# Will this change to a Trainium2 kernel pass its check?

The kernel runs 4 model parts in a row (lintf, samvit, mingru, tinystar) on the 8 cores of one Trainium2 chip. It is written with Tile and Bass and kept as a source tree under src/, which a build step joins into one file. The check builds it, runs it in the instruction-level simulator with the race detector on, and compares the outputs with a reference. The source before the change passes.

## The change

~~~diff
--- a/src/lintf/mlp.py
+++ b/src/lintf/mlp.py
@@ -9,7 +9,7 @@
 from src.common.warm import pace, spin
 from src.lintf import config as C
 from src.lintf.mix import ALL, RESIDUAL
-PARTS = (4, 1)
+PARTS = (4, 5)
 def norm(p, x1, gap):
     t, cols, bank = p.t, p.t("l.cols"), p.bank[RESIDUAL]
     root = statistics(p, bank.ap, [ALL], t("stat"), t("mean"), t("root")[:, 0:1], C.EPS, x1)
@@ -48,10 +48,11 @@
     def gelu(self):
         for bank, tiles, m in self.ups:
             self.hid += gelu(self.p, self.p.t("l.rest"), self.p.bank[bank], tiles, self.p.t("l.cols"), C.BIAS_UP, m)
-    def down(self, half):
+    def down(self, quarter):
         p, part = self.p, self.p.bank[PARTS[1]]
-        steps = [(p.t("l.rest")[:, j, :], p.t("l.down")[:, j, :], self.hid[j], p.stream.mark(f"l.down{half}")) for j in range(4 * half, 4 * half + 4)]
-        return chain(p, part.ap, steps, None if half else part.free, part="next" if half else "first")
+        tiles = range(2 * quarter, 2 * quarter + 2)
+        steps = [(p.t("l.rest")[:, j, :], p.t("l.down")[:, j, :], self.hid[j], p.stream.mark(f"l.down{j // 4}")) for j in tiles]
+        return chain(p, part.ap, steps, None if quarter else part.free, part="next" if quarter else "first")
 def stage(p, x1, gap, behind):
     t, bank = p.t, p.bank[RESIDUAL]
     spin(p, 2, 2)
--- a/src/mingru/windows.py
+++ b/src/mingru/windows.py
@@ -13,12 +13,13 @@
     t, cols = p.t, p.t("m.cols")
     m = columns(p, cols[:, 0 : C.SHIFTED], [(t("m.tall"), [slice(0, 128)]), (t("m.wide"), FOUR)], 2, p.stream.mark("m.vec"), p.act)
     return p.pool.after(m).tensor_scalar(cols[:, C.SHIFTED : C.SHIFTED + 1], cols[:, C.BIAS_F : C.BIAS_F + 1], C.SHIFT, 0.5, ALU.add, ALU.mult)
-def stage(p, folds, ready, halves):
+def stage(p, folds, ready, halves, gap):
     t, bank = p.t, p.bank[0]
     out = view(bank, 4, C.ROWS)
     for k, s in enumerate(FOUR):
         lane = p.pe.after(folds, halves, bank.free)
         m = (lane if k == 3 else lane.quiet).matmul(out[:, k, :], t("s.halves0")[:, s], t("m.fold")[:, 0 : C.ROWS], start=True, stop=True)
+    gap()
     bank.free = x = p.dve.after(m).tensor_copy(t("m.xq"), out)
     sq = p.dve.after(x).tensor_tensor(t("m.sq"), t("m.xq"), t("m.xq"), ALU.mult)
     gain = t("m.cols")[:, C.GAIN_A : C.GAIN_A + 8 : 2]
--- a/src/schedule.py
+++ b/src/schedule.py
@@ -67,22 +67,23 @@
             halves, tails = s_mlp.stage(p, heads, rest)
             p.stream.through("m.wo", after=halves.here)
             ready = m_windows.ahead(p)
-            piece = m_windows.stage(p, folds, ready, halves.there)
+            piece = m_windows.stage(p, folds, ready, halves.there, lambda: rest.down(0))
+            rest.down(1)
             p.act.engine.preload_act_table(FN.Silu)
             pieces = exchange.gather(p, "pieces", t("m.pieces"), t("m.piece").rearrange("p k r -> p (k r)"), piece)
             p.stream.through("m.up", after=pieces.here)
             y1 = m_windows.rows(p, tails.there)
             t_query.ahead(p)
             p.dve.after(p.stream.mark("t.vec")).tensor_scalar(t("t.eighth"), t("t.rows")[0:2, :], 0.125, None, ALU.mult)
-            rest.down(0)
-            t_keys.turn(p, range(0, 5), (4, 5, 6, 7))
+            rest.down(2)
+            t_keys.turn(p, range(0, 4), (6, 7))
             g = m_scan.stage(p, pieces, ready)
             norm.roots(p)
             trail = exchange.scatter(p, "trail", t("m.gT"), t("m.g"), g)
             p.stream.through("m.down", after=trail.here)
             m_mlp.early(p, y1)
-            part = rest.down(1)
-            t_keys.turn(p, range(5, 12), (3, 4, 5, 6))
+            part = rest.down(3)
+            t_keys.turn(p, range(4, 12), (3, 4, 1, 2))
             t_query.empty(p)
             y2, q1 = m_mlp.stage(p, trail, lambda: l_mlp.share(p, 1, side, part))
             norm.roots(p)
--- a/src/tinystar/attend.py
+++ b/src/tinystar/attend.py
@@ -57,18 +57,18 @@
 def stage(p, q, k, hT, gap):
     groups = range(C.GROUPS)
     raw = [scores(p, g, q, k) for g in groups]
-    v = new_rows(p, hT)
-    gap()
-    new = new_values(p, v)
     tops = [highest(p, g, raw[g]) for g in groups]
     marks = [raised(p, g, tops[g]) for g in groups]
-    kept = [keep_values(p, part) for part in new]
+    v = new_rows(p, hT)
     by_keys = [weights(p, 0, marks[0])]
     for g in groups:
         if g < 2:
             by_keys.append(weights(p, g + 1, marks[g + 1]))
         values(p, g, by_keys[g], None, range(5))
+        if g == 0:
+            kept = [keep_values(p, part) for part in new_values(p, v)]
     for g in groups:
         m = values(p, g, None, kept, (5,))
+    gap()
     return collected(p, m, p.dve.after(marks[-1]).reciprocal(p.t("t.inv"), p.t("t.tot")))
 
--- a/src/tinystar/keys.py
+++ b/src/tinystar/keys.py
@@ -1,16 +1,17 @@
 from src.common.turn import bf16
 def turn(p, seqs, banks):
-    t = p.t
-    ready = double(p, seqs)
-    for n, b in enumerate(seqs):
-        bank = p.bank[banks[n % len(banks)]]
-        dst = bf16(bank)[:, 0:384]
-        for i in range(3):
-            lane = p.pe.after(ready, p.stream.mark(f"t.kn{b // 4}"), bank.free)
-            src = t("t.kn")[:, b, 2 * i : 2 * i + 2, :].rearrange("p j e -> p (j e)")
-            m = (lane if i == 2 else lane.quiet).transpose(dst[:, i * 128 : i * 128 + 128], src, t("ident"))
-        out = t("t.kT")[:, b, :, :].rearrange("p i n -> p (i n)")
-        bank.free = p.dve.after(m).tensor_copy(out, dst) if n % 2 else p.act.after(m).copy(out, dst)
+    t, ready = p.t, double(p, seqs)
+    for n in range(0, len(seqs), 2):
+        pair = seqs[n : n + 2]
+        bank = p.bank[banks[n // 2 % len(banks)]]
+        dst = bf16(bank)[:, 0 : 384 * len(pair)]
+        for c, b in enumerate(pair):
+            for i in range(3):
+                lane = p.pe.after(ready, p.stream.mark(f"t.kn{b // 4}"), bank.free)
+                src, at = t("t.kn")[:, b, 2 * i : 2 * i + 2, :].rearrange("p j e -> p (j e)"), 384 * c + 128 * i
+                m = (lane if b == pair[-1] and i == 2 else lane.quiet).transpose(dst[:, at : at + 128], src, t("ident"))
+        out = t("t.kT")[:, pair[0] : pair[-1] + 1, :, :].rearrange("p b i n -> p (b i n)")
+        bank.free = p.dve.after(m).tensor_copy(out, dst) if n // 2 % 2 else p.act.after(m).copy(out, dst)
 def double(p, seqs):
     t, s = p.t, slice(seqs[0], seqs[-1] + 1)
     landed = p.stream.mark(*[f"t.kn{m}" for m in range(seqs[0] // 4, seqs[-1] // 4 + 1)])
~~~

## Review

The change moves PSUM banks, matmul order and value steps. Which files make up src/, so that the bank, semaphore and stream code can be located?

~~~text
$ wc -l src/*
    1 src/NAME
  206 src/build.py
   51 src/common/arena.py
   22 src/common/consts.py
    9 src/common/elu.py
   74 src/common/exchange.py
   25 src/common/gelu.py
    8 src/common/isa.py
   38 src/common/lanes.py
   16 src/common/mm.py
   32 src/common/norm.py
    3 src/common/outputs.py
   45 src/common/program.py
   23 src/common/slots.py
   63 src/common/stream.py
   60 src/common/thin.py
   20 src/common/turn.py
   42 src/common/vectors.py
   12 src/common/warm.py
   51 src/lintf/attend.py
   10 src/lintf/config.py
   22 src/lintf/loads.py
   58 src/lintf/mix.py
   75 src/lintf/mlp.py
   45 src/lintf/plan.py
   18 src/main.py
    9 src/mingru/config.py
    9 src/mingru/loads.py
   54 src/mingru/mlp.py
   47 src/mingru/plan.py
   22 src/mingru/scan.py
   32 src/mingru/windows.py
   58 src/samvit/attend.py
   13 src/samvit/config.py
   25 src/samvit/loads.py
   61 src/samvit/mlp.py
   46 src/samvit/plan.py
   48 src/samvit/scores.py
  110 src/schedule.py
   73 src/tinystar/attend.py
   11 src/tinystar/config.py
   17 src/tinystar/keys.py
   45 src/tinystar/loads.py
   36 src/tinystar/mlp.py
   60 src/tinystar/plan.py
   69 src/tinystar/query.py
   13 src/tinystar/residual.py
    7 src/tinystar/total.py
 1894 total
~~~

The listing showed 1894 lines, with src/schedule.py at 110 lines. In what order does src/schedule.py call the stages around rest.down, t_keys.turn and the attention of tinystar?

~~~text
$ cat -n src/schedule.py | sed -n '31,110p'
31	    m_small, gates, m_wo, m_mlp_weights = m_loads.batches(p)
32	    t_small, keys, values, t_first, t_late = t_loads.batches(p, core)
33	    for small in (s_small, m_small, t_small):
34	        p.stream.park(small)
35	    for batches in (s_weights, gates, keys, m_wo, m_mlp_weights, t_first, values, t_late):
36	        p.stream.add(batches)
37	def run(tc, ins, outs):
38	    with ExitStack() as stack, tc.manual_schedule():
39	        p = Program(tc, ins, outs, PLAN, stack)
40	        t, nc = p.t, p.nc
41	        p.stream.add(l_loads.batches(p))
42	        side = nc.vector.snap(nc.vector.partition_id() // 4)
43	        p.gathered = slots.gathered(p)
44	        with p.section("stack"):
45	            p.stream.through("l.rows2")
46	            core = nc.sync.partition_id()
47	            fill(p, core)
48	            norm.roots(p)
49	            consts.make(p)
50	            nc.gpsimd.remote_dma_hostgen_rebase()
51	            k, mine = l_attend.stage(p)
52	            states = exchange.gather(p, "states", t("l.states"), t("l.mine").rearrange("p j f -> p (j f)"), mine)
53	            s_attend.empty(p)
54	            p.stream.unpark("s.vec", "s.rows")
55	            p.stream.through("l.down1", after=states.here)
56	            part, rest = l_mlp.stage(p, l_mix.stage(p, k, states), lambda: s_attend.ahead(p), lambda: s_attend.prepare(p))
57	            norm.roots(p)
58	            send = l_mlp.share(p, 0, side, part)
59	            (rows,) = exchange.swap(p, send)
60	            p.stream.through("s.up2", after=rows.here)
61	            qk, v = s_attend.stage(p, l_mlp.output(p, 0, [rows.there, send[-1]]))
62	            folds = m_windows.prepare(p)
63	            mT = s_scores.stage(p, qk, v)
64	            (heads,) = exchange.swap(p, ("heads", t("s.other"), t("s.mT").rearrange("p j r -> p (j r)"), mT))
65	            p.stream.through("t.kn1", after=heads.here)
66	            s_mlp.early(p, mT)
67	            halves, tails = s_mlp.stage(p, heads, rest)
68	            p.stream.through("m.wo", after=halves.here)
69	            ready = m_windows.ahead(p)
70	            piece = m_windows.stage(p, folds, ready, halves.there)
71	            p.act.engine.preload_act_table(FN.Silu)
72	            pieces = exchange.gather(p, "pieces", t("m.pieces"), t("m.piece").rearrange("p k r -> p (k r)"), piece)
73	            p.stream.through("m.up", after=pieces.here)
74	            y1 = m_windows.rows(p, tails.there)
75	            t_query.ahead(p)
76	            p.dve.after(p.stream.mark("t.vec")).tensor_scalar(t("t.eighth"), t("t.rows")[0:2, :], 0.125, None, ALU.mult)
77	            rest.down(0)
78	            t_keys.turn(p, range(0, 5), (4, 5, 6, 7))
79	            g = m_scan.stage(p, pieces, ready)
80	            norm.roots(p)
81	            trail = exchange.scatter(p, "trail", t("m.gT"), t("m.g"), g)
82	            p.stream.through("m.down", after=trail.here)
83	            m_mlp.early(p, y1)
84	            part = rest.down(1)
85	            t_keys.turn(p, range(5, 12), (3, 4, 5, 6))
86	            t_query.empty(p)
87	            y2, q1 = m_mlp.stage(p, trail, lambda: l_mlp.share(p, 1, side, part))
88	            norm.roots(p)
89	            q, k, hT = t_query.stage(p, y2)
90	            outs = [(slots.by_fours(p.gathered[name]), lambda rank, name=name: t("m." + name)) for name in ("y1", "y2")]
91	            mT = t_attend.stage(p, q, k, hT, lambda: exchange.to_first(p, "y1y2", outs, [y1, m_mlp.output(p)]))
92	            h2 = t_mlp.project(p, mT)
93	            y0 = l_mlp.output(p, 1, q1)
94	            h2s = exchange.gather(p, "h2s", t("t.h2s"), t("t.h2T").rearrange("p k r -> p (k r)"), h2)
95	            own = lambda rank: t("l.y")[:, 1 - rank // 4, :]
96	            exchange.to_first(p, "y0", [(slots.by_rank(p.gathered["y0"]), own)], y0)
97	            for name in p.gathered:
98	                p.foreign.append((h2s.here.sem, h2s.here.count, p.gathered[name]))
99	            t_mlp.rows(p)
100	            warm.spin(p, 6, 2)
101	            part = t_mlp.stage(p, h2s)
102	            shares = exchange.scatter(p, "shares", t("t.shares"), t("t.part"), part, "R p (S c) -> S p R c")
103	            exchange.gather(p, "all", t("t.all"), t("t.y"), t_total.stage(p, shares))
104	        with tc.If(core == 0):
105	            outputs.copy(p, p.outs[1], p.gathered["y1"], 4)
106	            n = 8 * m_config.CRIT
107	            outputs.copy(p, p.outs[2][m_config.LENGTH - n :, :], p.gathered["y2"][:n, :], 3)
108	            outputs.copy(p, p.outs[2][: m_config.LENGTH - n, :], p.gathered["y2"][n:, :], 7)
109	            outputs.copy(p, p.outs[0], p.gathered["y0"], 8)
110	        nc.scalar.dma_start(out=p.outs[3], in_=t("t.all").rearrange("p s c -> p (s c)"))
~~~

src/schedule.py lines 56 to 102 gave the stage order: down(0) and down(1) stand at lines 77 and 84, with turn at 78 and 85. What do src/lintf/mlp.py lines 1 to 75 do with PARTS, rest, gelu and share?

~~~text
$ cat -n src/lintf/mlp.py | sed -n '1,75p'
1	from concourse import bass
2	from src.common import exchange
3	from src.common.gelu import gelu, up, up_gelu
4	from src.common.isa import ALU, FN
5	from src.common.mm import bias_row, chain
6	from src.common.norm import centred, statistics
7	from src.common.turn import bf16, scaled, turn
8	from src.common.vectors import FOUR, hidden
9	from src.common.warm import pace, spin
10	from src.lintf import config as C
11	from src.lintf.mix import ALL, RESIDUAL
12	PARTS = (4, 1)
13	def norm(p, x1, gap):
14	    t, cols, bank = p.t, p.t("l.cols"), p.bank[RESIDUAL]
15	    root = statistics(p, bank.ap, [ALL], t("stat"), t("mean"), t("root")[:, 0:1], C.EPS, x1)
16	    p.act.engine.preload_act_table(FN.Gelu_apprx_tanh)
17	    gap()
18	    spin(p, 2, 2, after=p.steps[0])
19	    spin(p, 2, 2, after=p.steps[1])
20	    xn = centred(p, t("l.xn"), bank.ap, t("mean"), t("root")[:, 0:1], root)
21	    bank.free = xn
22	    low, high = turn(p, t("l.xn"), (4, 5), (FOUR[0:2], FOUR[2:4]), xn)
23	    marks = []
24	    for lane, b, turned, first in ((p.dve, 4, low, 0), (p.act, 5, high, 2)):
25	        for n in range(2):
26	            k = first + n
27	            m = scaled(p, lane, t("l.h2T")[:, k, :], bf16(p.bank[b])[:, n * 128 : n * 128 + 128],
28	                       C.column(cols, C.NORM_M, k, C.GAIN), C.column(cols, C.NORM_M, k, C.BIAS), turned)
29	        p.bank[b].free = m
30	        marks.append(m)
31	    return marks
32	def rows_of(p, slot):
33	    return p.t("l.h2s")[:, slot, :].rearrange("p (k r) -> p k r", k=4)
34	def product(p, there):
35	    t, part = p.t, p.bank[PARTS[0]]
36	    landed = [p.stream.mark("l.up")] * 2
37	    hid = up_gelu(p, t("l.hid"), rows_of(p, 0), t("l.up"), t("l.cols"), C.BIAS_UP, (0, 1), there, landed, units=hidden(8))
38	    steps = [(t("l.hid")[:, j, :], t("l.down")[:, j, :], hid[j], p.stream.mark(f"l.down{j // 4}")) for j in range(8)]
39	    return chain(p, part.ap, steps, part.free)
40	class Rest:
41	    def __init__(self, p, there):
42	        self.p, self.there, self.ups, self.hid = p, there, [], []
43	    def up(self, half, bank):
44	        p = self.p
45	        tiles = range(4 * half, 4 * half + 4)
46	        m = up(p, p.bank[bank], tiles, 128, rows_of(p, 1), p.t("l.up"), hidden(8), [self.there, p.stream.mark("l.up")])
47	        self.ups.append((bank, tiles, m))
48	    def gelu(self):
49	        for bank, tiles, m in self.ups:
50	            self.hid += gelu(self.p, self.p.t("l.rest"), self.p.bank[bank], tiles, self.p.t("l.cols"), C.BIAS_UP, m)
51	    def down(self, half):
52	        p, part = self.p, self.p.bank[PARTS[1]]
53	        steps = [(p.t("l.rest")[:, j, :], p.t("l.down")[:, j, :], self.hid[j], p.stream.mark(f"l.down{half}")) for j in range(4 * half, 4 * half + 4)]
54	        return chain(p, part.ap, steps, None if half else part.free, part="next" if half else "first")
55	def stage(p, x1, gap, behind):
56	    t, bank = p.t, p.bank[RESIDUAL]
57	    spin(p, 2, 2)
58	    h2 = norm(p, x1, gap)
59	    there, here = exchange.share(p, "h2", [t("l.h2s")[:, k, :] for k in range(2)], t("l.h2T").rearrange("p k r -> p (k r)"), h2)
60	    p.stream.through("s.wk", after=here)
61	    m = chain(p, bank.ap, [bias_row(p, t("l.rows"), C.ROW_DOWN, ALL, 128)], bank.free, part="next")
62	    bank.free = p.residual = p.act.after(m).copy(t("l.x1z")[:, 0, :], bank.ap)
63	    behind()
64	    spin(p, 2, 2)
65	    pace(p, 2, 3, t("l.xn"), h2)
66	    return product(p, there[0]), Rest(p, there[1])
67	def share(p, slot, side, part):
68	    t, bank = p.t, p.bank[PARTS[slot]]
69	    own = 1 - side if slot == 0 else side
70	    residual = t("l.x1z")[:, bass.ds(own, 1), :].rearrange("p a n -> p (a n)")
71	    bank.free = p.dve.after(part, p.residual, p.empty).tensor_tensor(t("l.q")[:, slot, :], bank.ap, residual, ALU.add)
72	    return f"q{slot}", t("l.qfar")[:, slot, :], t("l.q")[:, slot, :], bank.free
73	def output(p, slot, ready):
74	    t, s = p.t, slice(slot, slot + 1)
75	    return p.dve.after(ready).tensor_tensor(t("l.y")[:, s, :], t("l.q")[:, s, :], t("l.qfar")[:, s, :], ALU.add)
~~~

How do after, quiet and the semaphore counts work in src/common/lanes.py?

~~~text
$ cat -n src/common/lanes.py | sed -n '1,38p'
1	EPOCH = [0]
2	class Mark:
3	    def __init__(self, sem, count):
4	        self.sem, self.count, self.epoch = sem, count, EPOCH[0]
5	class Quiet:
6	    def __init__(self, lane):
7	        self.lane = lane
8	    def __getattr__(self, op):
9	        return lambda *args, **how: self.lane.issue(op, False, args, how)
10	class Lane:
11	    def __init__(self, name, engine, sem):
12	        self.name, self.engine, self.sem = name, engine, sem
13	        self.quiet = Quiet(self)
14	        self.begin()
15	    def begin(self):
16	        self.count, self.covered, self.seen, self.touched = 0, True, {}, {}
17	    def after(self, *marks):
18	        for m in marks:
19	            if isinstance(m, (list, tuple)):
20	                self.after(*m)
21	            elif m is not None and m.epoch == EPOCH[0] and self.seen.get(id(m.sem), 0) < m.count:
22	                self.engine.wait_ge(m.sem, m.count)
23	                self.seen[id(m.sem)] = m.count
24	        return self
25	    def issue(self, op, marked, args, how):
26	        for a in (*args, *how.values()):
27	            tensor = getattr(a, "tensor", None)
28	            if tensor is not None and tensor.name not in self.touched:
29	                self.touched[tensor.name] = a
30	        inst = getattr(self.engine, op)(*args, **how)
31	        self.covered = marked
32	        if not marked:
33	            return None
34	        inst.then_inc(self.sem, 1)
35	        self.count += 1
36	        return Mark(self.sem, self.count)
37	    def __getattr__(self, op):
38	        return lambda *args, **how: self.issue(op, True, args, how)
~~~

src/lintf/mlp.py lines 51 to 54 and 67 to 71 showed bank PARTS[1] held open from the first part until share; a bank's free mark becomes a wait through after in src/common/lanes.py, lines 17 to 24. Hazards: bank 5 shared with another live user, stale hid or stream marks, attention order. Which lines of src/mingru name banks?

~~~text
$ grep -rnE 'bank|pairs' src/mingru
src/mingru/windows.py:17:    t, bank = p.t, p.bank[0]
src/mingru/windows.py:18:    out = view(bank, 4, C.ROWS)
src/mingru/windows.py:20:        lane = p.pe.after(folds, halves, bank.free)
src/mingru/windows.py:22:    bank.free = x = p.dve.after(m).tensor_copy(t("m.xq"), out)
src/mingru/windows.py:25:    return rms_norm(p, t("m.piece"), t("m.xq"), t("m.sq"), gain, (t("m.xg"), t("m.root")), C.EPS, p.bank[1], [sq, ready])
src/mingru/windows.py:27:    t, fold, low, high = p.t, p.t("m.fold"), p.bank[2], p.bank[3]
src/mingru/mlp.py:12:    return view(p.bank[RESIDUAL], 4, C.BOTH)[:, :, who * C.ROWS : (who + 1) * C.ROWS]
src/mingru/mlp.py:14:    t, bank = p.t, p.bank[RESIDUAL]
src/mingru/mlp.py:16:    return onto_tiles(p, rows_of(p, 0), steps, [y1, bank.free])
src/mingru/mlp.py:18:    t, rows, bank = p.t, C.ROWS, p.bank[RESIDUAL]
src/mingru/mlp.py:21:    m = turned_product(p, bank, t("m.wo"), steps, rows, 4, [trail.there, p.stream.mark("m.wo")], onto=True, pitch=C.BOTH)
src/mingru/mlp.py:25:    h2 = rms_norm(p, h2T.rearrange("p (k r) -> p k r", k=4), x1, t("m.sq"), gain, (t("m.xg"), t("m.root")), C.EPS, p.bank[0], sq)
src/mingru/mlp.py:36:                m = chain(p, p.bank[b].ap[:, cols], [(w[:, k, tile(HALF * c + n)], both[:, :, k, :]) for k in range(4)], [h2, far.there, p.stream.mark("m.gate", "m.up"), p.bank[b].free])
src/mingru/mlp.py:38:                g = p.act.after(m).activation(t("m.sg")[:, HALF * c : HALF * c + HALF, :], view(p.bank[gb], HALF, C.BOTH), FN.Silu)
src/mingru/mlp.py:39:        hid.append(p.dve.after(m, g).tensor_tensor(t("m.hid")[:, HALF * c : HALF * c + HALF, :], view(p.bank[ub], HALF, C.BOTH), t("m.sg")[:, HALF * c : HALF * c + HALF, :], ALU.mult))
src/mingru/mlp.py:40:        p.bank[gb].free, p.bank[ub].free = g, hid[-1]
src/mingru/mlp.py:42:    m = turned_product(p, bank, t("m.down"), steps, C.BOTH, 4, onto=True)
src/mingru/mlp.py:48:    bank.free = parts[1]
src/mingru/mlp.py:51:    t, bank = p.t, p.bank[1]
src/mingru/mlp.py:52:    m = rows_again(p, bank, t("m.yT"), p.bank[RESIDUAL].free)
src/mingru/mlp.py:53:    bank.free = p.act.after(m).copy(t("m.y2"), bf16(bank, C.ROWS)[:, 0:512])
src/mingru/mlp.py:54:    return bank.free
src/mingru/scan.py:6:    f, u, y = (p.bank[b].ap[:, 0 : C.LENGTH] for b in (4, 5, 6))
src/mingru/scan.py:9:    mf, mu, my = chain(p, f, over(t("m.wf")), [pieces.there, p.stream.mark("m.wf", "m.wu", "m.wy"), [p.bank[b].free for b in (4, 5, 6)]]), chain(p, u, over(t("m.wu"))), chain(p, y, over(t("m.wy")))
src/mingru/scan.py:16:    p.bank[4].free, p.bank[5].free, p.bank[6].free = a, d, s
~~~

The list showed src/mingru/scan.py line 6 using banks 4, 5 and 6, so the new PARTS[1] bank 5 may be overwritten while a sum stays open. What do src/mingru/scan.py lines 1 to 22 write, read and wait for?

~~~text
$ cat -n src/mingru/scan.py | sed -n '1,22p'
1	from src.common.isa import ALU, FN
2	from src.common.mm import chain
3	from src.mingru import config as C
4	def stage(p, pieces, columns_ready):
5	    t, cols = p.t, p.t("m.cols")
6	    f, u, y = (p.bank[b].ap[:, 0 : C.LENGTH] for b in (4, 5, 6))
7	    x = t("m.pieces").rearrange("p r (k m j) -> p k m r j", k=4, j=4)
8	    over = lambda w: [(w[:, k, :], x[:, k, :, :, :]) for k in range(4)]
9	    mf, mu, my = chain(p, f, over(t("m.wf")), [pieces.there, p.stream.mark("m.wf", "m.wu", "m.wy"), [p.bank[b].free for b in (4, 5, 6)]]), chain(p, u, over(t("m.wu"))), chain(p, y, over(t("m.wy")))
10	    th, keep, feed, trail, side = (t("m." + n) for n in ("th", "keep", "feed", "trail", "side"))
11	    a = p.act.after(mf, columns_ready).activation(th, f, FN.Tanh, bias=cols[:, C.SHIFTED : C.SHIFTED + 1], scale=0.5)
12	    k = p.act.after(a).activation(keep, th, FN.Identity, bias=p.t("eps")[:, 2:3], scale=0.5)
13	    b = p.dve.after(a).tensor_scalar(feed, th, -0.5, 0.5, ALU.mult, ALU.add)
14	    d = p.dve.after(mu, b).scalar_tensor_tensor(feed, u, cols[:, C.BIAS_U : C.BIAS_U + 1], feed, ALU.add, ALU.mult)
15	    s = p.act.after(my).activation(side, y, FN.Silu)
16	    p.bank[4].free, p.bank[5].free, p.bank[6].free = a, d, s
17	    d = p.dve.after(k, d).tensor_tensor_scan(trail, keep, feed, 0.0, ALU.mult, ALU.add)
18	    split = lambda x, first, n: x[:, first : first + 8 * n].rearrange("p (m s j) -> p s m j", s=8, j=4)
19	    for dst, first, n in ((slice(0, C.CRIT), 8 * C.REST, C.CRIT), (slice(C.CRIT, C.ROWS), 0, C.REST)):
20	        out = t("m.g")[:, :, dst].rearrange("p s (m j) -> p s m j", j=4)
21	        m = p.dve.after(d, s).tensor_tensor(out, split(trail, first, n), split(side, first, n), ALU.mult)
22	    return m
~~~

src/mingru/scan.py line 9 calls chain, as does src/lintf/mlp.py line 54. What do the start and stop flags and the parts first and next mean in src/common/mm.py?

~~~text
$ cat -n src/common/mm.py | sed -n '1,16p'
1	def chain(p, out, steps, ready=None, part=None):
2	    for i, (a, b, *marks) in enumerate(steps):
3	        last = i == len(steps) - 1
4	        lane = p.pe.after(ready, marks)
5	        m = (lane if last else lane.quiet).matmul(out, a, b, start=part != "next" and i == 0, stop=last, skip_group_check=part is not None)
6	    return m
7	def rows_by(xT, w, cols):
8	    return [(xT[:, k, :], w[:, k, cols]) for k in range(xT.shape[1])]
9	def cols_by(xT, w, cols):
10	    return [(w[:, k, cols], xT[:, k, :]) for k in range(xT.shape[1])]
11	def bias_row(p, stack, i, cols, rows):
12	    n = i + 1
13	    return (p.t("ident")[:n, i : i + 1].to_broadcast([n, rows]), stack[:n, cols])
14	def bias_col(p, stack, i, cols, rows):
15	    n = i + 1
16	    return (stack[:n, cols], p.t("ident")[:n, i : i + 1].to_broadcast([n, rows]))
~~~

The bank list of src/mingru/mlp.py showed ring banks without their numbers. What PE waits and banks does early (called between scan and the last down) have in src/mingru/mlp.py lines 1 to 54?

~~~text
$ cat -n src/mingru/mlp.py | sed -n '1,54p'
1	from src.common import exchange
2	from src.common.isa import ALU, FN
3	from src.common.mm import bias_col, chain
4	from src.common.thin import onto_tiles, rms_norm, rows_again, tile, turned_product, view
5	from src.common.turn import bf16
6	from src.common.warm import spin
7	from src.mingru import config as C
8	RESIDUAL = 7
9	RING = ((1, 2), (3, 4))
10	HALF = 3
11	def rows_of(p, who):
12	    return view(p.bank[RESIDUAL], 4, C.BOTH)[:, :, who * C.ROWS : (who + 1) * C.ROWS]
13	def early(p, y1):
14	    t, bank = p.t, p.bank[RESIDUAL]
15	    steps = [(k, *step) for k in range(4) for step in ((t("m.y1")[:, tile(k)], t("m.order")), bias_col(p, t("m.rows"), 0, tile(k), C.ROWS))]
16	    return onto_tiles(p, rows_of(p, 0), steps, [y1, bank.free])
17	def stage(p, trail, other):
18	    t, rows, bank = p.t, C.ROWS, p.bank[RESIDUAL]
19	    x1, h2T = rows_of(p, 0), t("m.h2")[:, 0, :]
20	    steps = [(r, t("m.gT")[:, r, :]) for r in range(8)]
21	    m = turned_product(p, bank, t("m.wo"), steps, rows, 4, [trail.there, p.stream.mark("m.wo")], onto=True, pitch=C.BOTH)
22	    sq = p.act.after(m).activation(t("m.sq"), x1, FN.Square)
23	    spin(p, 5, 2)
24	    gain = t("m.cols")[:, C.GAIN_M : C.GAIN_M + 4]
25	    h2 = rms_norm(p, h2T.rearrange("p (k r) -> p k r", k=4), x1, t("m.sq"), gain, (t("m.xg"), t("m.root")), C.EPS, p.bank[0], sq)
26	    p.act.engine.preload_act_table(FN.Silu)
27	    (far,) = exchange.swap(p, ("m_h2", t("m.h2")[:, 1, :], h2T, h2))
28	    p.stream.through("t.wq1", after=far.here)
29	    send = other()
30	    spin(p, 5, 3)
31	    hid, both = [], t("m.h2").rearrange("p s (k r) -> p s k r", k=4)
32	    for c, (gb, ub) in enumerate(RING):
33	        for b, w in ((gb, t("m.gate")), (ub, t("m.up"))):
34	            for n in range(HALF):
35	                cols = slice(n * C.BOTH, (n + 1) * C.BOTH)
36	                m = chain(p, p.bank[b].ap[:, cols], [(w[:, k, tile(HALF * c + n)], both[:, :, k, :]) for k in range(4)], [h2, far.there, p.stream.mark("m.gate", "m.up"), p.bank[b].free])
37	            if b == gb:
38	                g = p.act.after(m).activation(t("m.sg")[:, HALF * c : HALF * c + HALF, :], view(p.bank[gb], HALF, C.BOTH), FN.Silu)
39	        hid.append(p.dve.after(m, g).tensor_tensor(t("m.hid")[:, HALF * c : HALF * c + HALF, :], view(p.bank[ub], HALF, C.BOTH), t("m.sg")[:, HALF * c : HALF * c + HALF, :], ALU.mult))
40	        p.bank[gb].free, p.bank[ub].free = g, hid[-1]
41	    steps = [(j, t("m.hid")[:, j, :], hid[j // HALF], p.stream.mark("m.down")) for j in range(2 * HALF)]
42	    m = turned_product(p, bank, t("m.down"), steps, C.BOTH, 4, onto=True)
43	    share = p.dve.after(m).tensor_copy(t("m.pT"), rows_of(p, 1))
44	    swapped, later = exchange.swap(p, ("m_p", t("m.far"), t("m.pT").rearrange("p k r -> p (k r)"), share), send)
45	    p.stream.through("t.down", after=swapped.here)
46	    other = t("m.far").rearrange("p (k r) -> p k r", k=4)
47	    parts = [p.dve.after(swapped.there, share).tensor_tensor(t("m.yT")[:, :, s], x1[:, :, s], other[:, :, s], ALU.add) for s in (slice(0, C.CRIT), slice(C.CRIT, rows))]
48	    bank.free = parts[1]
49	    return parts[0], [later.there, send[-1]]
50	def output(p):
51	    t, bank = p.t, p.bank[1]
52	    m = rows_again(p, bank, t("m.yT"), p.bank[RESIDUAL].free)
53	    bank.free = p.act.after(m).copy(t("m.y2"), bf16(bank, C.ROWS)[:, 0:512])
54	    return bank.free
~~~

src/mingru/scan.py line 9 restarts bank 5 between two parts of the open sum, and line 14 reads it on DVE. Lines 13 to 16 of src/mingru/mlp.py pass y1 and bank 7's free mark to onto_tiles. What does onto_tiles wait for, and what do rows_again, turned_product and rms_norm do in src/common/thin.py?

~~~text
$ cat -n src/common/thin.py | sed -n '1,60p'
1	from src.common.isa import ALU
2	from src.common.mm import chain
3	from src.common.norm import root_of
4	from src.common.turn import bf16
5	def tile(k):
6	    return slice(128 * k, 128 * k + 128)
7	def view(bank, tiles, rows):
8	    return bank.ap[:, 0 : tiles * rows].rearrange("p (k r) -> p k r", k=tiles)
9	def turned_product(p, bank, w, steps, rows, tiles, ready=None, onto=False, pitch=None):
10	    pitch = pitch or rows
11	    for i, (k, x, *marks) in enumerate(steps):
12	        for j in range(tiles):
13	            last = i == len(steps) - 1 and j == tiles - 1
14	            lane = p.pe.after(ready, marks, None if onto else bank.free)
15	            m = (lane if last else lane.quiet).matmul(
16	                bank.ap[:, j * pitch : j * pitch + rows], w[:, k, tile(j)], x,
17	                start=i == 0 and j == 0 and not onto, stop=last, skip_group_check=True)
18	    return m
19	def onto_tiles(p, out, steps, ready):
20	    for i, (k, a, b) in enumerate(steps):
21	        lane = p.pe.after(ready)
22	        m = (lane if i == len(steps) - 1 else lane.quiet).matmul(out[:, k, :], a, b, start=i == 0, stop=True, skip_group_check=True)
23	    return m
24	def sums(p, bank, parts, ready):
25	    ones = p.t("ones").to_broadcast([128, 128])
26	    return chain(p, bank.ap[:, 0 : parts[0].shape[-1]], [(ones, x) for x in parts], [ready, bank.free])
27	def over_tiles(x, tiles):
28	    rows = x.shape[-1]
29	    return x.rearrange("p (a r) -> p a r", a=1).to_broadcast([128, tiles, rows])
30	def over_rows(columns, rows):
31	    tiles = columns.shape[-1]
32	    return columns.rearrange("p (k a) -> p k a", a=1).to_broadcast([128, tiles, rows])
33	def rms_norm(p, out, x, sq, gain, room, eps, bank, ready):
34	    scaled, root = room
35	    tiles, rows = x.shape[1], x.shape[2]
36	    m = sums(p, bank, [sq[:, k, :] for k in range(tiles)], ready)
37	    g = p.dve.after(ready).tensor_tensor(scaled, x, over_rows(gain, rows), ALU.mult)
38	    m = bank.free = root_of(p, root, bank.ap[:, 0:rows], 1.0 / (128 * tiles), eps, m)
39	    return p.dve.after(g, m).tensor_tensor(out, scaled, over_tiles(root, tiles), ALU.mult)
40	def layer_norm(p, out, x, xb, order, gain, bias, room, eps, bank, ready, x_ready=None):
41	    centred, sq, scaled, root = room
42	    tiles, rows, n = x.shape[1], x.shape[2], 128 * len(order)
43	    m = sums(p, bank, [xb[:, k, :] for k in order], ready)
44	    mean = over_tiles(bank.ap[:, 0:rows], tiles)
45	    c = p.dve.after(m, ready, x_ready).scalar_tensor_tensor(centred, mean, -1.0 / n, x, ALU.mult, ALU.add)
46	    bank.free = c
47	    m = p.dve.after(c).tensor_tensor(sq, centred, centred, ALU.mult)
48	    m = sums(p, bank, [sq[:, k, :] for k in order], m)
49	    parts = [(0, tiles)] + ([(tiles, len(order))] if len(order) > tiles else [])
50	    for a, b in parts:
51	        g = p.dve.after(c).tensor_tensor(scaled[:, a:b, :], centred[:, 0 : b - a, :], over_rows(gain[:, a:b], rows), ALU.mult)
52	    m = bank.free = root_of(p, root, bank.ap[:, 0:rows], 1.0 / n, eps, m)
53	    m = p.dve.after(g, m).tensor_tensor(scaled, scaled, over_tiles(root, len(order)), ALU.mult)
54	    return p.dve.after(m).tensor_tensor(out, scaled, over_rows(bias, rows), ALU.add)
55	def rows_again(p, bank, src, ready):
56	    dst, tiles = bf16(bank, src.shape[-1]), src.shape[1]
57	    for k in range(tiles):
58	        lane = p.pe.after(ready, bank.free)
59	        m = (lane if k == tiles - 1 else lane.quiet).transpose(dst[:, tile(k)], src[:, k, :], p.t("ident"))
60	    return m
~~~

The attention order also changes. In src/tinystar/attend.py, which banks do scores, raised, weights, values and collected take, and what do they wait for?

~~~text
$ cat -n src/tinystar/attend.py | sed -n '1,73p'
1	from src.common.isa import ALU, FN, XY
2	from src.common.turn import bf16
3	from src.tinystar import config as C
4	from src.tinystar.query import keep_values, new_rows, new_values
5	ODD = 321
6	MIX = 3
7	def scores(p, g, q, k):
8	    t, pair = p.t, p.pairs[1 + g]
9	    for s in range(C.PER_GROUP):
10	        b, out = C.PER_GROUP * g + s, slice(C.PAD * s, C.PAD * s + C.PAD)
11	        for half in range(2):
12	            lo = 64 * half
13	            lane = p.pe.after(q, k, p.bank[2 + 2 * g].free, p.bank[3 + 2 * g].free)
14	            lane.quiet.matmul(pair[out, half, 0:384], t("t.qq")[lo : lo + 64, b, :], t("t.kT")[lo : lo + 64, b, :, :].rearrange("p i n -> p (i n)"), start=True, stop=True)
15	    ones = t("ident")[0:1, 0:1].to_broadcast([1, 128])
16	    return p.pe.after(p.voids).matmul(pair[:, 1, ODD:384], ones, t("t.void"), start=False, stop=True, skip_group_check=True)
17	def highest(p, g, m):
18	    return p.dve.after(m).tensor_reduce(p.t("t.top")[:, g : g + 1], p.pairs[1 + g][:, :, 0:384], XY, ALU.max, negate=True)
19	def raised(p, g, top):
20	    t, pair = p.t, p.pairs[1 + g]
21	    m = p.act.after(top).activation(t("t.pr")[:, g, :, :], pair[:, :, 0:384], FN.Exp, bias=t("t.top")[:, g : g + 1], accum_out=t("t.tot")[:, g : g + 1])
22	    p.bank[2 + 2 * g].free = p.bank[3 + 2 * g].free = m
23	    return m
24	def weights(p, g, m):
25	    t, bank = p.t, p.bank[2 + 2 * g]
26	    dst = bf16(bank)[:, 0:768].rearrange("p (j r) -> p j r", j=6)
27	    for j in range(6):
28	        lane = p.pe.after(m, bank.free)
29	        a = (j // 2) * 128
30	        k = (lane if j == 5 else lane.quiet).transpose(dst[:, j, :], t("t.pr")[:, g, j % 2, a : a + 128], t("ident"))
31	    bank.free = p.dve.after(k).tensor_copy(t("t.prT")[:, g, :, :], dst)
32	    return bank.free
33	def values(p, g, m, v, blocks):
34	    t, out = p.t, p.bank[MIX].ap[:, 64 * g : 64 * g + 64]
35	    for j in blocks:
36	        n = 128 if j < 5 else 65
37	        for s in range(C.PER_GROUP):
38	            b, rows = C.PER_GROUP * g + s, slice(C.PAD * s, C.PAD * s + C.PAD)
39	            lane = p.pe.after(m, p.stream.mark("t.vn0", "t.vn1", "t.vn2"), v if j == 5 else None, p.bank[MIX].free)
40	            last = j == 5 and s == 3 and g == C.GROUPS - 1
41	            r = (lane if last else lane.quiet).matmul(out[rows, :], t("t.prT")[:n, g, j, rows], t("t.vn")[:n, b, j, :], start=g == 0 and j == 0, stop=j == 5, skip_group_check=True)
42	    return r
43	def collected(p, m, inv):
44	    t, bank = p.t, p.bank[6]
45	    src = p.bank[MIX].ap[:, 0:192].rearrange("p (g e) -> p g e", g=3)
46	    d = p.dve.after(m, inv).tensor_tensor(t("t.mix"), src, t("t.inv").rearrange("p (g a) -> p g a", a=1).to_broadcast([128, 3, 64]), ALU.mult)
47	    p.bank[MIX].free = d
48	    dst = bf16(bank)[0:64, 0:384]
49	    for g in range(C.GROUPS):
50	        lane = p.pe.after(d, bank.free)
51	        k = (lane if g == 2 else lane.quiet).transpose(dst[:, 128 * g : 128 * g + 128], t("t.mix")[:, g, :], t("ident"))
52	    by_seq = dst.rearrange("p (b r) -> p b r", r=C.PAD)
53	    for par in range(2):
54	        d = p.dve.after(k).tensor_copy(t("t.mT")[64 * par : 64 * par + 64, :, :], by_seq[:, :, 6 * par : 6 * par + 6].rearrange("p b j -> p j b"))
55	    bank.free = d
56	    return d
57	def stage(p, q, k, hT, gap):
58	    groups = range(C.GROUPS)
59	    raw = [scores(p, g, q, k) for g in groups]
60	    v = new_rows(p, hT)
61	    gap()
62	    new = new_values(p, v)
63	    tops = [highest(p, g, raw[g]) for g in groups]
64	    marks = [raised(p, g, tops[g]) for g in groups]
65	    kept = [keep_values(p, part) for part in new]
66	    by_keys = [weights(p, 0, marks[0])]
67	    for g in groups:
68	        if g < 2:
69	            by_keys.append(weights(p, g + 1, marks[g + 1]))
70	        values(p, g, by_keys[g], None, range(5))
71	    for g in groups:
72	        m = values(p, g, None, kept, (5,))
73	    return collected(p, m, p.dve.after(marks[-1]).reciprocal(p.t("t.inv"), p.t("t.tot")))
~~~

src/tinystar/attend.py line 4 takes new_values and keep_values from src/tinystar/query.py. Which banks and waits do src/tinystar/query.py lines 1 to 69 hold?

~~~text
$ cat -n src/tinystar/query.py | sed -n '1,69p'
1	from src.common.isa import ALU
2	from src.common.mm import bias_col, bias_row, chain, cols_by, rows_by
3	from src.common.thin import layer_norm, over_rows, tile, view
4	from src.common.vectors import columns
5	from src.tinystar import config as C
6	from src.tinystar.residual import early
7	B = C.SEQS
8	def ahead(p):
9	    t, pool = p.t, p.pool
10	    m = columns(p, t("t.cols"), [(t("t.tall"), [tile(0)])], 3, p.stream.mark("t.vec"), p.act)
11	    bias = t("t.cols")[:, C.BIAS_Q : C.BIAS_Q + 6]
12	    p.bias_q = pool.after(m).tensor_scalar(bias, bias, C.SCALE, None, ALU.mult)
13	    pool.tensor_copy(t("t.swap")[:, 0:64], t("ident")[:, 64:128])
14	    pool.tensor_copy(t("t.swap")[:, 64:128], t("ident")[:, 0:64])
15	    p.voids = pool.memset(t("t.void"), C.VOID)
16	    p.prepared = pool.after(p.stream.mark("t.pick")).tensor_copy(t("t.sel"), t("t.pick"))
17	def empty(p):
18	    p.zeros = p.pool.memset(p.t("t.qq"), 0.0)
19	def norm(p, out, x, xb, order, gain, bias, ready, x_ready=None):
20	    t, cols = p.t, p.t("t.cols")
21	    room = [t("t.c")[:, 0 : x.shape[1], :], t("t.sq")[:, 0 : x.shape[1], :], t("t.cg"), t("t.root")]
22	    return layer_norm(p, out, x, xb, order, cols[:, gain : gain + 6], cols[:, bias : bias + 6], room, C.EPS, p.bank[0], ready, x_ready)
23	def stage(p, y2):
24	    t, cols = p.t, p.t("t.cols")
25	    x = t("m.yT")[:, :, 0:B]
26	    hT = norm(p, t("t.hT"), x, x, C.ORDER, C.GAIN_A, C.BIAS_A, y2)
27	    p.res = early(p, y2)
28	    p.doubled = p.dve.after(p.stream.mark("t.wk")).tensor_copy(t("t.wk")[:, :, 1, :], t("t.wk")[:, :, 0, :])
29	    q, qb = None, p.bank[1]
30	    for j in range(6):
31	        q = chain(p, qb.ap[:, j * B : j * B + B], cols_by(t("t.hT"), t("t.wq"), tile(j)), [hT, p.stream.mark("t.wq0", "t.wq1"), qb.free])
32	    q = p.dve.after(q, p.bias_q).scalar_tensor_tensor(t("t.qT"), view(qb, 6, B), C.SCALE, over_rows(cols[:, C.BIAS_Q : C.BIAS_Q + 6], B), ALU.mult, ALU.add)
33	    qb.free = q
34	    s = chain(p, p.bank[0].ap[:, 0 : 6 * B], [(t("t.swap"), t("t.qT").rearrange("p k r -> p (k r)"))], [q, p.prepared, p.bank[0].free])
35	    swapped = view(p.bank[0], 6, B)
36	    marks = []
37	    for lo, even, odd in ((0, t("t.qT"), swapped), (64, swapped, t("t.qT"))):
38	        for first, src in ((0, even), (6, odd)):
39	            dst, part = t("t.qq")[lo : lo + 64, :, first : first + 6], src[lo : lo + 64, :, :].rearrange("p k r -> p r k")
40	            marks.append(p.act.after(s, p.zeros).copy(dst, part) if src is swapped else p.dve.after(s, p.zeros).tensor_copy(dst, part))
41	    p.bank[0].free = marks
42	    return marks, new_key(p, hT), hT
43	def new_key(p, hT):
44	    t, kb = p.t, p.bank[2]
45	    wk = t("t.wk").rearrange("p k a e -> p k (a e)")
46	    k = chain(p, kb.ap[:, 0:B], cols_by(t("t.hT"), wk, tile(0)) + [bias_col(p, t("t.rows"), C.ROW_K, tile(0), B)], [hT, p.doubled, kb.free])
47	    kb.free = p.act.after(k).copy(t("t.kT")[64:128, :, 2, 64], kb.ap[64:128, 0:B])
48	    return kb.free
49	def new_rows(p, hT):
50	    t, vb = p.t, p.bank[0]
51	    steps = rows_by(t("t.hT"), t("t.wv"), slice(0, 64)) + [bias_row(p, t("t.rows"), C.ROW_V, slice(0, 64), B)]
52	    v = chain(p, vb.ap[:B, 0:64], steps, [hT, vb.free, p.stream.mark("t.wv")])
53	    vb.free = p.act.after(v).copy(t("t.vnew"), vb.ap[:B, 0:64])
54	    return vb.free
55	def new_values(p, v):
56	    t, marks = p.t, []
57	    for bank, seqs in ((0, range(0, 8)), (1, range(8, B))):
58	        for b in seqs:
59	            lane = p.pe.after(v, p.bank[bank].free)
60	            out = p.bank[bank].ap[64:65, (b % 8) * 64 : (b % 8) * 64 + 64]
61	            m = (lane if b == seqs[-1] else lane.quiet).matmul(out, t("ident")[:B, b : b + 1], t("t.vnew"), start=True, stop=True)
62	        marks.append((bank, seqs, m))
63	    return marks
64	def keep_values(p, part):
65	    bank, seqs, m = part
66	    src = p.bank[bank].ap[64:65, 0 : 64 * len(seqs)].rearrange("p (b e) -> p b e", e=64)
67	    dst = p.t("t.vn")[64:65, seqs[0] : seqs[-1] + 1, 5, :]
68	    p.bank[bank].free = p.act.after(m, p.stream.mark("t.vn0", "t.vn1", "t.vn2")).copy(dst, src)
69	    return p.bank[bank].free
~~~

The overlap of scan with the sum depends on mingru's LENGTH. Which values do LENGTH, ROWS, BOTH, CRIT and REST take in src/mingru/config.py?

~~~text
$ grep -rnE . src/mingru/config.py
1:EPS = 1e-6
2:SHIFT = 1.5
3:WIDTH = 512
4:OWN = 64
5:CRIT, REST = 12, 28
6:ROWS = CRIT + REST
7:BOTH = 2 * ROWS
8:LENGTH = 320
9:BIAS_U, BIAS_F, GAIN_M, GAIN_A, SHIFTED = 0, 1, 2, 6, 14
~~~

The bank 5 conflict stays unguarded: by the printed lines PE reaches the last down with waits on y1 and bank 7 only, while DVE reads bank 5. The attention banks close through bank.free; arena placement stays open. Does the check report a data race on bank 5?

## Verdict

1. PARTS[1] moves from bank 1 to bank 5. The sum opens in m_windows.stage and closes with down(3), before share reads it.
2. src/mingru/scan.py lines 6 and 9 use banks 4, 5 and 6, with columns 0 to LENGTH = 320; the chain for u restarts bank 5 with start=True between down(2) and down(3). Before, the sum lay in bank 1.
3. scan.py line 14 reads u in bank 5 on DVE after mu and b, where b follows the tanh on ACT. Its mark d is stored as bank 5's free mark.
4. down(3) passes ready None (src/lintf/mlp.py down), so PE never waits for d there. Between scan and down(3), PE has early, which waits for y1 and bank 7's free mark, both set before d; the hid and l.down marks are also older. The second turn comes after down(3). The PE write and the DVE read are therefore unordered: a data race.
5. Even with luck in time, scan overwrites 320 columns of the sum: wrong values behind the race.
6. Pairs in turn take 768 bf16 columns, guarded by bank.free. In attention, rows_again waits for bank 1's free mark, set by keep_values.
7. Open: arena placement of m.y2 beside the later attention tiles. The race weighs most.

Forecast: data race.

## The check

~~~text
tile_stack_lintf_samvit_mingru_tinystar.py: 46 modules, 1739 lines
E   concourse.bass_interp.WorkerRaceCondition: Worker process crashed during simulation: 1 (exit code 1), 2 (exit code 1), 3 (exit code 1), 4 (exit code 1), 5 (exit code 1), 6 (exit code 1), 7 (exit code 1), 8 (exit code 1)
E   Worker 1 raised bass_rust.PsumBankConflict: PSUM bank conflict (core 0): PE WRITE(pair2) and the earlier DVE READ(pair2) both use PSUM bank 5, partitions 0-31, and nothing orders them: the earlier instruction is DVE instruction #64 and engine PE is only synchronized with DVE instructions through #62. Two engines may not access one 2048-byte PSUM bank within the same 32-partition quadrant at the same time, reads included and whether or not their bytes overlap (here partitions 0-127 on DVE and 0-127 on PE): the bank is one single-ported RAM per partition and the hardware does not arbitrate. On trn2 the NEFF runs to completion and NRT reports TRAINIUM_NC_ERROR_TYPE_PSUM_COLLISION (NRT_EXEC_COMPLETED_WITH_ERR, code 1004), a colliding read can return corrupted data and a colliding Activation or DVE write is mostly dropped; measured for every pairing of a PE write, an Activation read or write and a DVE read or write in one block, clean across quadrants and across banks. Order the two with a semaphore wait, or put them on different banks. (neuron-cc's scheduler fences such pairs, in a p
E   Prior Instruction I-2627 : DVE TensorScalarPtr wait:S[lane_dve]>=63 out=[dt.float32@timed_kernel/m.feed_2615_set:[[320, 128], [1, 320]]] in=[dt.float32@pair2_set+512:[[1024, 128], [1, 320]], dt.float32@timed_kernel/m.cols_2486_set:[[15, 128], [1, 1]], dt.float32@timed_kernel/m.feed_2615_set:[[320, 128], [1, 320]]] op0=AluOpType.add reverse0=False op1=AluOpType.mult reverse1=False apply_transpose=False is_tensor_scalar_addr=False is_scalar_tensor_tensor=True is_tensor_tensor_scan=False negate_second_output=False  update:S[lane_dve]++1 layer=timed_kernel
E   Current Instruction I-2660 :  PE Matmult out=[dt.float32@pair2_set+512:[[1024, 128], [1, 512]]] in=[dt.bfloat16@timed_kernel/l.down_106_set+3072:[[4096, 128], [1, 512]], dt.bfloat16@timed_kernel/l.rest_2413_set+768:[[1024, 128], [1, 128]]] start_tensor_calc=False stop_tensor_calc=False tile_size=(128, 128) tile_position=(0, 0)  layer=timed_kernel
E   Prior READ AP: PhysicalAccessPattern(ap=[[1024, 128], [1, 320]], offset=512, dtype=dt.float32, dynamic_ap_info=None, memref='pair2', memsetref='pair2_set', shape_register=None, bass_ap=None)
E   Current WRITE AP: PhysicalAccessPattern(ap=[[1024, 128], [1, 512]], offset=512, dtype=dt.float32, dynamic_ap_info=None, memref='pair2', memsetref='pair2_set', shape_register=None, bass_ap=None)
E   Prior Instruction Traceback:
E     File "test_sim_stack_lintf_samvit_mingru_tinystar.py", line 1161, in test_tile_stack_lintf_samvit_mingru_tinystar
E       _rtest()
E     File "test_sim_stack_lintf_samvit_mingru_tinystar.py", line 867, in test_tile_stack_lintf_samvit_mingru_tinystar
E       _ret = tile_stack_lintf_samvit_mingru_tinystar_kernel(tc, ins, outs)
E     File "src/main.py:18, in tile_stack_lintf_samvit_mingru_tinystar_kernel
E       schedule__run(tc, ins, outs)
E     File "src/schedule.py:80, in schedule__run
E       g = mingru_scan__stage(p, pieces, ready)
E     File "src/mingru/scan.py:14, in mingru_scan__stage
E       d = p.dve.after(mu, b).scalar_tensor_tensor(feed, u, cols[:, mingru_config__BIAS_U : mingru_config__BIAS_U + 1], feed, common_isa__ALU.add, common_isa__ALU.mult)
E     File "src/common/lanes.py:38, in <lambda>
E       return lambda *args, **how: self.issue(op, True, args, how)
E     File "src/common/lanes.py:30, in issue
E       inst = getattr(self.engine, op)(*args, **how)
E   Current Instruction Traceback:
E     File "test_sim_stack_lintf_samvit_mingru_tinystar.py", line 1161, in test_tile_stack_lintf_samvit_mingru_tinystar
E       _rtest()
E     File "test_sim_stack_lintf_samvit_mingru_tinystar.py", line 867, in test_tile_stack_lintf_samvit_mingru_tinystar
E       _ret = tile_stack_lintf_samvit_mingru_tinystar_kernel(tc, ins, outs)
E     File "src/main.py:18, in tile_stack_lintf_samvit_mingru_tinystar_kernel
E       schedule__run(tc, ins, outs)
E     File "src/schedule.py:85, in schedule__run
E       part = rest.down(3)
E     File "src/lintf/mlp.py:55, in down
E       return common_mm__chain(p, part.ap, steps, None if quarter else part.free, part="next" if quarter else "first")
E     File "src/common/mm.py:5, in common_mm__chain
E       m = (lane if last else lane.quiet).matmul(out, a, b, start=part != "next" and i == 0, stop=last, skip_group_check=part is not None)
E     File "src/common/lanes.py:9, in <lambda>
E       return lambda *args, **how: self.lane.issue(op, False, args, how)
E     File "src/common/lanes.py:30, in issue
E       inst = getattr(self.engine, op)(*args, **how)
E   (The other workers' errors are in this exception's `raised`, and on stderr.)
1 failed
~~~

## Finding the cause

The run raised PsumBankConflict on bank 5, between the DVE read at src/mingru/scan.py line 14 and down(3), as the lines suggested. Bank 1 has no user between rms_norm and the second turn in the lines read. Until when do m.y2 and m.yT live in src/mingru/plan.py?

~~~text
$ cat -n src/mingru/plan.py | sed -n '1,47p'
1	from src.common.arena import pack
2	from src.common.isa import BF16, F32
3	FIRST, A, G, M, T = "l_attend", "m_scan", "m_gates", "m_mlp", "t_attend"
4	PLAN = [
5	    *pack("const", 1024, ("s_attend", M), [
6	        ("m.tall", (6, 128), BF16),
7	        ("m.wide", (1, 512), BF16),
8	        ("m.rows", (1, 512), BF16),
9	        ("m.cols", (128, 15), F32),
10	        ("m.fold", (128, 64), BF16),
11	        ("m.order", (64, 40), BF16),
12	    ]),
13	    *pack("w3", 0, (FIRST, M), [
14	        ("m.wy", (128, 4, 128), BF16),
15	        ("m.wu", (128, 4, 128), BF16),
16	        ("m.wf", (128, 4, 128), BF16),
17	        ("m.wo", (128, 8, 512), BF16),
18	    ]),
19	    *pack("w1", 0, ("m_scan", M), [
20	        ("m.gate", (128, 4, 768), BF16),
21	        ("m.up", (128, 4, 768), BF16),
22	    ]),
23	    *pack("w2", 14336, ("m_scan", M), [("m.down", (128, 6, 512), BF16)]),
24	    *pack("act", 0, (A, T), [("m.y1", (64, 768), BF16)]),
25	    *pack("act", 2048, (A, M), [
26	        ("m.xq", (128, 4, 40), BF16),
27	        ("m.sq", (128, 4, 40), BF16),
28	        ("m.xg", (128, 4, 40), F32),
29	        ("m.root", (128, 40), F32),
30	        ("m.piece", (128, 4, 40), BF16),
31	    ]),
32	    *pack("act", 5120, (A, M), [
33	        ("m.th", (128, 320), F32),
34	        ("m.keep", (128, 320), F32),
35	        ("m.feed", (128, 320), F32),
36	        ("m.trail", (128, 320), F32),
37	        ("m.side", (128, 320), F32),
38	        ("m.g", (128, 8, 40), BF16),
39	    ]),
40	    *pack("act", 12288, (A, T), [
41	        ("m.sg", (128, 6, 80), F32),
42	        ("m.hid", (128, 6, 80), BF16),
43	        ("m.pT", (128, 4, 40), BF16),
44	        ("m.yT", (128, 4, 40), BF16),
45	        ("m.y2", (40, 512), BF16),
46	    ]),
47	]
~~~

Which tiles of src/tinystar/plan.py share bytes with m.y2 and m.yT while the attention runs?

~~~text
$ cat -n src/tinystar/plan.py | sed -n '1,60p'
1	from src.common.arena import pack
2	from src.common.isa import BF16, F32
3	FIRST, A, M, S = "l_attend", "t_attend", "t_mlp", "t_sum"
4	PLAN = [
5	    *pack("const", 4608, ("s_attend", S), [
6	        ("t.cols", (128, 40), F32),
7	        ("t.tall", (39, 128), BF16),
8	        ("t.sel", (12, 96), BF16),
9	        ("t.swap", (128, 128), BF16),
10	    ]),
11	    *pack("const", 15616, (FIRST, S), [
12	        ("t.rows", (4, 768), BF16),
13	        ("t.eighth", (2, 768), BF16),
14	        ("t.pick", (12, 96), F32),
15	        ("t.void", (1, 63), BF16),
16	    ]),
17	    *pack("w4", 0, (FIRST, A), [("t.kn", (128, 12, 6, 64), BF16)]),
18	    *pack("w4", 9216, ("m_mlp", A), [("t.vn", (128, 12, 6, 64), BF16)]),
19	    *pack("w4", 18432, ("s_mlp", A), [("t.kT", (128, 12, 3, 128), BF16)]),
20	    *pack("w1", 36864, ("m_scan", A), [
21	        ("t.wq", (128, 6, 768), BF16),
22	        ("t.wk", (128, 6, 2, 64), BF16),
23	        ("t.wv", (128, 6, 64), BF16),
24	    ]),
25	    *pack("w2", 20480, ("m_scan", S), [
26	        ("t.wo", (128, 6, 768), BF16),
27	        ("t.up", (128, 6, 384), BF16),
28	        ("t.down", (128, 3, 768), BF16),
29	    ]),
30	    *pack("act", 2048, (A, S), [
31	        ("t.c", (128, 6, 12), F32),
32	        ("t.sq", (128, 6, 12), BF16),
33	        ("t.cg", (128, 6, 12), F32),
34	        ("t.root", (128, 12), F32),
35	        ("t.hT", (128, 6, 12), BF16),
36	        ("t.xb", (128, 6, 12), BF16),
37	        ("t.qT", (128, 6, 12), BF16),
38	        ("t.vnew", (12, 64), BF16),
39	        ("t.top", (128, 3), F32),
40	        ("t.tot", (128, 3), F32),
41	        ("t.inv", (128, 3), F32),
42	        ("t.mT", (128, 6, 12), BF16),
43	        ("t.h2T", (128, 6, 12), BF16),
44	    ]),
45	    *pack("act", 4096, (A, S), [
46	        ("t.qq", (128, 12, 32), BF16),
47	        ("t.mix", (128, 3, 64), BF16),
48	        ("t.x1", (12, 768), BF16),
49	        ("t.hid", (128, 3, 96), BF16),
50	        ("t.res", (128, 6, 12), F32),
51	    ]),
52	    *pack("w2", 0, (A, S), [
53	        ("t.pr", (128, 3, 2, 384), BF16),
54	        ("t.prT", (128, 3, 6, 128), BF16),
55	    ]),
56	    *pack("w2", 9216, (M, S), [
57	        ("t.part", (96, 768), BF16),
58	        ("t.y", (96, 96), BF16),
59	    ]),
60	]
~~~

How does src/common/arena.py place tiles and retire them between stages?

~~~text
$ cat -n src/common/arena.py | sed -n '1,51p'
1	from concourse import mybir
2	from src.common.isa import BF16, F32
3	STAGES = ("l_attend", "l_mlp", "s_attend", "s_mlp", "m_scan", "m_gates", "m_mlp", "t_attend", "t_mlp", "t_sum")
4	SIZES = {
5	    "const": 19968,
6	    "w1": 49152,
7	    "w2": 61440,
8	    "w3": 11264,
9	    "w4": 27648,
10	    "recv": 17664,
11	    "act": 22528,
12	}
13	START = {}
14	for _name, _size in SIZES.items():
15	    START[_name] = sum(SIZES[k] for k in START)
16	TOTAL = sum(SIZES.values())
17	WIDTH = {BF16: 2, F32: 4}
18	def pack(region, start, span, items):
19	    out, at = [], start
20	    for name, shape, dtype in items:
21	        free = WIDTH[dtype]
22	        for n in shape[1:]:
23	            free *= n
24	        out.append((name, START[region] + at, free, shape, dtype, (STAGES.index(span[0]), STAGES.index(span[1]))))
25	        at += (free + 31) // 32 * 32
26	    assert at <= SIZES[region], f"{region}: {at} bytes packed, {SIZES[region]} in the region"
27	    return out
28	def check(plan):
29	    assert len({p[0] for p in plan}) == len(plan), "two tensors of one name"
30	    for i, (a, at, n, _, _, span) in enumerate(plan):
31	        for b, bt, m, _, _, other in plan[:i]:
32	            if at < bt + m and bt < at + n and span[0] <= other[1] and other[0] <= span[1]:
33	                raise AssertionError(f"{a} and {b} share bytes in one stage")
34	class Arena:
35	    def __init__(self, tc, plan, stack):
36	        check(plan)
37	        nc = self.nc = tc.nc
38	        base = (nc.sbuf_base + 63) // 64 * 64
39	        pad = base - nc.sbuf_base
40	        stack.enter_context(nc.sbuf_tensor("arena", [128, TOTAL + pad], mybir.dt.uint8))
41	        self.plan = {p[0]: p for p in plan}
42	        self.base, self.placed = base, {}
43	        self.pairs = [stack.enter_context(nc.psum_tensor(f"pair{i}", [128, 2, 512], F32)) for i in range(4)]
44	    def ap(self, name):
45	        if name not in self.placed:
46	            _, at, _, shape, dtype, _ = self.plan[name]
47	            self.placed[name] = self.nc.alloc_sbuf_tensor_at(name, list(shape), dtype, offset=self.base + at)
48	        t = self.placed[name]
49	        return t[tuple(slice(None) for _ in shape_of(t))]
50	def shape_of(t):
51	    return t.shape
~~~

Which lines of src/ name a fixed bank number in spin, columns or pace, for moving scan to bank 1 and the spins to bank 6?

~~~text
$ grep -rnE 'spin\(|pace\(|columns\(p|turn\(p|bank\[[0-9]\]' src
src/tinystar/query.py:10:    m = columns(p, t("t.cols"), [(t("t.tall"), [tile(0)])], 3, p.stream.mark("t.vec"), p.act)
src/tinystar/query.py:22:    return layer_norm(p, out, x, xb, order, cols[:, gain : gain + 6], cols[:, bias : bias + 6], room, C.EPS, p.bank[0], ready, x_ready)
src/tinystar/query.py:29:    q, qb = None, p.bank[1]
src/tinystar/query.py:34:    s = chain(p, p.bank[0].ap[:, 0 : 6 * B], [(t("t.swap"), t("t.qT").rearrange("p k r -> p (k r)"))], [q, p.prepared, p.bank[0].free])
src/tinystar/query.py:35:    swapped = view(p.bank[0], 6, B)
src/tinystar/query.py:41:    p.bank[0].free = marks
src/tinystar/query.py:44:    t, kb = p.t, p.bank[2]
src/tinystar/query.py:50:    t, vb = p.t, p.bank[0]
src/tinystar/total.py:4:    t, n, bank = p.t, C.TOTAL, p.bank[0]
src/tinystar/mlp.py:20:    t, bank = p.t, p.bank[2]
src/tinystar/mlp.py:23:    spin(p, 6, 1)
src/tinystar/attend.py:44:    t, bank = p.t, p.bank[6]
src/tinystar/keys.py:2:def turn(p, seqs, banks):
src/samvit/mlp.py:19:        chain(p, out, steps, [p.bank[2].free, p.bank[3].free, p.stream.mark("s.own")], part="first")
src/samvit/mlp.py:31:    spin(p, 4, 1, after=p.steps[1])
src/samvit/mlp.py:32:    turned = turn(p, t("s.xn"), (6, 0), (SIX[4:6], SIX[0:4]), xn)
src/samvit/mlp.py:49:    spin(p, 4, 2)
src/samvit/scores.py:30:    spin(p, 4, 3)
src/samvit/scores.py:33:    spin(p, 4, 1)
src/samvit/attend.py:16:    columns(p, p.t("s.cols")[:, 0 : C.BIAS_UP], parts, 1, p.stream.mark("s.vec"), p.act)
src/samvit/attend.py:31:    spin(p, 2, 1, after=p.steps[0])
src/samvit/attend.py:32:    turned = turn(p, t("s.xn")[:, 0:512], (1, 0), (REPEATED[4:6], REPEATED[0:4]), xn)[::-1]
src/samvit/attend.py:44:    vb = p.bank[4]
src/schedule.py:79:            t_keys.turn(p, range(0, 4), (6, 7))
src/schedule.py:86:            t_keys.turn(p, range(4, 12), (3, 4, 1, 2))
src/schedule.py:101:            warm.spin(p, 6, 2)
src/common/turn.py:4:def turn(p, src, banks, tiles, ready):
src/common/warm.py:1:def spin(p, bank, count, after=None):
src/common/warm.py:9:def pace(p, bank, steps, rows, ready):
src/common/warm.py:12:        spin(p, bank, 2, after=ready)
src/common/vectors.py:30:def columns(p, cols, parts, bank, ready, lane):
src/mingru/windows.py:14:    m = columns(p, cols[:, 0 : C.SHIFTED], [(t("m.tall"), [slice(0, 128)]), (t("m.wide"), FOUR)], 2, p.stream.mark("m.vec"), p.act)
src/mingru/windows.py:17:    t, bank = p.t, p.bank[0]
src/mingru/windows.py:26:    return rms_norm(p, t("m.piece"), t("m.xq"), t("m.sq"), gain, (t("m.xg"), t("m.root")), C.EPS, p.bank[1], [sq, ready])
src/mingru/windows.py:28:    t, fold, low, high = p.t, p.t("m.fold"), p.bank[2], p.bank[3]
src/mingru/mlp.py:23:    spin(p, 5, 2)
src/mingru/mlp.py:25:    h2 = rms_norm(p, h2T.rearrange("p (k r) -> p k r", k=4), x1, t("m.sq"), gain, (t("m.xg"), t("m.root")), C.EPS, p.bank[0], sq)
src/mingru/mlp.py:30:    spin(p, 5, 3)
src/mingru/mlp.py:51:    t, bank = p.t, p.bank[1]
src/mingru/scan.py:16:    p.bank[4].free, p.bank[5].free, p.bank[6].free = a, d, s
(63 lines in all)
~~~

Which bank does early in src/tinystar/residual.py open, and with which waits, now that bank 1 carries scan's u earlier on?

~~~text
$ cat -n src/tinystar/residual.py | sed -n '1,13p'
1	from src.common.isa import ALU
2	from src.common.thin import over_rows
3	from src.tinystar import config as C
4	B = C.SEQS
5	TURNED = 1
6	PAIR = 2
7	def banks(p, rows):
8	    return [p.pairs[PAIR][:rows, 0, :], p.pairs[PAIR][:rows, 1, 0:256]]
9	def early(p, y2):
10	    t = p.t
11	    bias = t("t.cols")[:, C.BIAS_O : C.BIAS_O + 6]
12	    p.pool.after(y2).tensor_tensor(t("t.res")[:, 0:4, :], t("m.yT")[:, :, 0:B], over_rows(bias[:, 0:4], B), ALU.add)
13	    return p.pool.tensor_tensor(t("t.res")[:, 4:6, :], t("m.yT")[:, 0:2, 0:B], over_rows(bias[:, 4:6], B), ALU.add)
~~~

The function check in src/common/arena.py, called when Arena is built, guards shared bytes by stage, which closes the placement of m.y2; early in residual.py runs on pool and opens no bank. What does the project step of src/tinystar/mlp.py wait for?

~~~text
$ cat -n src/tinystar/mlp.py | sed -n '10,36p'
10	def project(p, mT):
11	    t, bank = p.t, p.bank[TURNED]
12	    product = view(bank, 6, B)
13	    m = turned_product(p, bank, t("t.wo"), [(k, t("t.mT")[:, k, :]) for k in range(6)], B, 6, [mT, p.stream.mark("t.wo")])
14	    xb = p.dve.after(m, p.res).tensor_tensor(t("t.xb"), product, t("t.res"), ALU.add)
15	    bank.free = p.dve.tensor_tensor(t("t.cg"), product, t("t.res"), ALU.add)
16	    h2 = norm(p, t("t.h2T"), t("t.cg"), t("t.xb"), range(6), C.GAIN_M, C.BIAS_M, xb, bank.free)
17	    p.act.engine.preload_act_table(FN.Gelu_apprx_tanh)
18	    return h2
19	def rows(p):
20	    t, bank = p.t, p.bank[2]
21	    m = rows_again(p, bank, t("t.xb"), None)
22	    bank.free = x1 = p.act.after(m).copy(t("t.x1"), bf16(bank, B)[:, 0:768])
23	    spin(p, 6, 1)
24	    for c, out in enumerate(banks(p, C.TOTAL)):
25	        steps = [bias_row(p, t("t.eighth"), C.ROW_DOWN, C.COLS[c], C.TOTAL), (t("t.sel"), t("t.x1")[:, C.COLS[c]], x1)]
26	        chain(p, out, steps, p.bank[4 + c].free, part="first")
27	def stage(p, h2s):
28	    t = p.t
29	    x = t("t.h2s").rearrange("p s (k m j) -> p k m s j", k=6, j=4)
30	    hid = up_gelu(p, t("t.hid"), x, t("t.up"), t("t.cols"), C.BIAS_UP, (0, 1, 3), h2s.there, [p.stream.mark("t.up")] * 3, per_bank=1)
31	    marks = []
32	    for c, out in enumerate(banks(p, C.TOTAL)):
33	        steps = [(t("t.hid")[:, j, :], t("t.down")[:, j, C.COLS[c]], hid[j], p.stream.mark("t.down")) for j in range(3)]
34	        m = chain(p, out, steps, part="next")
35	        marks.append(p.dve.after(m).tensor_copy(t("t.part")[:, C.COLS[c]], out) if c == 0 else p.act.after(m).copy(t("t.part")[:, C.COLS[c]], out))
36	    return marks
~~~

project in src/tinystar/mlp.py waits for bank 1's free mark, so the moved gap stays ordered there. The patch keeps the sum in bank 5, gives scan's u bank 1 and moves the two spins of src/mingru/mlp.py to bank 6. Does the changed kernel pass with bank 5 held by the sum alone?

The check names a PSUM bank conflict on bank 5: PE matmul of down(3) (src/schedule.py line 85) against the earlier DVE read of u at src/mingru/scan.py line 14. The message says PE is synchronized with DVE through #62 and the read is #64. The line PARTS = (4, 5) in src/lintf/mlp.py set it off: the sum of rest.down, formerly in bank 1, now stays open in bank 5 from m_windows.stage until share. Scan restarts bank 5 for u in between (lines 6 and 9) and reads it after the tanh on ACT, while down(3) continues with part next and passes ready None, so without the bank's free mark. The spins of src/mingru/mlp.py lines 23 and 30 also write bank 5; the first comes before share and would overwrite the sum.

~~~diff
--- a/src/mingru/mlp.py
+++ b/src/mingru/mlp.py
@@ -20,14 +20,14 @@
     steps = [(r, t("m.gT")[:, r, :]) for r in range(8)]
     m = turned_product(p, bank, t("m.wo"), steps, rows, 4, [trail.there, p.stream.mark("m.wo")], onto=True, pitch=C.BOTH)
     sq = p.act.after(m).activation(t("m.sq"), x1, FN.Square)
-    spin(p, 5, 2)
+    spin(p, 6, 2)
     gain = t("m.cols")[:, C.GAIN_M : C.GAIN_M + 4]
     h2 = rms_norm(p, h2T.rearrange("p (k r) -> p k r", k=4), x1, t("m.sq"), gain, (t("m.xg"), t("m.root")), C.EPS, p.bank[0], sq)
     p.act.engine.preload_act_table(FN.Silu)
     (far,) = exchange.swap(p, ("m_h2", t("m.h2")[:, 1, :], h2T, h2))
     p.stream.through("t.wq1", after=far.here)
     send = other()
-    spin(p, 5, 3)
+    spin(p, 6, 3)
     hid, both = [], t("m.h2").rearrange("p s (k r) -> p s k r", k=4)
     for c, (gb, ub) in enumerate(RING):
         for b, w in ((gb, t("m.gate")), (ub, t("m.up"))):
--- a/src/mingru/scan.py
+++ b/src/mingru/scan.py
@@ -3,17 +3,17 @@
 from src.mingru import config as C
 def stage(p, pieces, columns_ready):
     t, cols = p.t, p.t("m.cols")
-    f, u, y = (p.bank[b].ap[:, 0 : C.LENGTH] for b in (4, 5, 6))
+    f, u, y = (p.bank[b].ap[:, 0 : C.LENGTH] for b in (4, 1, 6))
     x = t("m.pieces").rearrange("p r (k m j) -> p k m r j", k=4, j=4)
     over = lambda w: [(w[:, k, :], x[:, k, :, :, :]) for k in range(4)]
-    mf, mu, my = chain(p, f, over(t("m.wf")), [pieces.there, p.stream.mark("m.wf", "m.wu", "m.wy"), [p.bank[b].free for b in (4, 5, 6)]]), chain(p, u, over(t("m.wu"))), chain(p, y, over(t("m.wy")))
+    mf, mu, my = chain(p, f, over(t("m.wf")), [pieces.there, p.stream.mark("m.wf", "m.wu", "m.wy"), [p.bank[b].free for b in (4, 1, 6)]]), chain(p, u, over(t("m.wu"))), chain(p, y, over(t("m.wy")))
     th, keep, feed, trail, side = (t("m." + n) for n in ("th", "keep", "feed", "trail", "side"))
     a = p.act.after(mf, columns_ready).activation(th, f, FN.Tanh, bias=cols[:, C.SHIFTED : C.SHIFTED + 1], scale=0.5)
     k = p.act.after(a).activation(keep, th, FN.Identity, bias=p.t("eps")[:, 2:3], scale=0.5)
     b = p.dve.after(a).tensor_scalar(feed, th, -0.5, 0.5, ALU.mult, ALU.add)
     d = p.dve.after(mu, b).scalar_tensor_tensor(feed, u, cols[:, C.BIAS_U : C.BIAS_U + 1], feed, ALU.add, ALU.mult)
     s = p.act.after(my).activation(side, y, FN.Silu)
-    p.bank[4].free, p.bank[5].free, p.bank[6].free = a, d, s
+    p.bank[4].free, p.bank[1].free, p.bank[6].free = a, d, s
     d = p.dve.after(k, d).tensor_tensor_scan(trail, keep, feed, 0.0, ALU.mult, ALU.add)
     split = lambda x, first, n: x[:, first : first + 8 * n].rearrange("p (m s j) -> p s m j", s=8, j=4)
     for dst, first, n in ((slice(0, C.CRIT), 8 * C.REST, C.CRIT), (slice(C.CRIT, C.ROWS), 0, C.REST)):
~~~

The kernel likely passes: bank 5 holds the open sum from down(0) to share, scan's u takes bank 1 after the root on ACT and before the second turn, and the spins write bank 6 after scan's y has been read. The moved attention steps stay ordered by bank marks.

~~~text
tile_stack_lintf_samvit_mingru_tinystar.py: 46 modules, 1739 lines
Relative error of output 0 in the simulator: 3.418e-03
Relative error of output 1 in the simulator: 4.462e-03
Relative error of output 2 in the simulator: 5.450e-03
Relative error of output 3 in the simulator: 6.437e-03
1 passed
~~~

The fix was run again with one part left out at a time (lines of the changed kernel):
- src/mingru/mlp.py:23: needed; without it: E   AssertionError: relative error 3.275890e-01 > 2e-2 in output 0
- src/mingru/mlp.py:30: not needed, the check passes without it.
- src/mingru/scan.py:6: needed; without it: E   concourse.bass_interp.WorkerRaceCondition: Worker process crashed during simulation: 1 (exit code 1), 2 (exit code 1), 3 (exit code 1), 4 (exit code 1), 5 (exit code 1), 6 (exit code 1), 7 (exit c
- src/mingru/scan.py:9: not needed, the check passes without it.
- src/mingru/scan.py:16: not needed, the check passes without it.

What is left of the fix, which passes:

~~~diff
--- a/src/mingru/mlp.py
+++ b/src/mingru/mlp.py
@@ -20,7 +20,7 @@
     steps = [(r, t("m.gT")[:, r, :]) for r in range(8)]
     m = turned_product(p, bank, t("m.wo"), steps, rows, 4, [trail.there, p.stream.mark("m.wo")], onto=True, pitch=C.BOTH)
     sq = p.act.after(m).activation(t("m.sq"), x1, FN.Square)
-    spin(p, 5, 2)
+    spin(p, 6, 2)
     gain = t("m.cols")[:, C.GAIN_M : C.GAIN_M + 4]
     h2 = rms_norm(p, h2T.rearrange("p (k r) -> p k r", k=4), x1, t("m.sq"), gain, (t("m.xg"), t("m.root")), C.EPS, p.bank[0], sq)
     p.act.engine.preload_act_table(FN.Silu)
--- a/src/mingru/scan.py
+++ b/src/mingru/scan.py
@@ -3,7 +3,7 @@
 from src.mingru import config as C
 def stage(p, pieces, columns_ready):
     t, cols = p.t, p.t("m.cols")
-    f, u, y = (p.bank[b].ap[:, 0 : C.LENGTH] for b in (4, 5, 6))
+    f, u, y = (p.bank[b].ap[:, 0 : C.LENGTH] for b in (4, 1, 6))
     x = t("m.pieces").rearrange("p r (k m j) -> p k m r j", k=4, j=4)
     over = lambda w: [(w[:, k, :], x[:, k, :, :, :]) for k in range(4)]
     mf, mu, my = chain(p, f, over(t("m.wf")), [pieces.there, p.stream.mark("m.wf", "m.wu", "m.wy"), [p.bank[b].free for b in (4, 5, 6)]]), chain(p, u, over(t("m.wu"))), chain(p, y, over(t("m.wy")))
~~~

## Why

The change moves the sum of rest.down from PSUM bank 1 to bank 5 (PARTS in src/lintf/mlp.py) and opens it in m_windows.stage; share reads it after down(3). In between, src/mingru/scan.py restarts bank 5 for u (lines 6 and 9), and DVE reads u at line 14. down(3) passes ready None, so its PE write, synchronized with DVE only through #62, is unordered against read #64: PsumBankConflict. With scan.py line 6 left out of the fix, WorkerRaceCondition returned; with src/mingru/mlp.py line 23 left out, the spin stayed on bank 5 and output 0 had relative error 0.328. What scan's restart does to the values is not isolated. In these runs, the check passed where no other step wrote the sum's bank between the first down and share, and failed where scan or the earlier spin did.

Read before the verdict: src/schedule.py:31-110, src/lintf/mlp.py:1-75, src/common/lanes.py:1-38, src/mingru/scan.py:1-22, src/common/mm.py:1-16, src/mingru/mlp.py:1-54, src/common/thin.py:1-60, src/tinystar/attend.py:1-73, src/tinystar/query.py:1-69.
